# Will this change to a Trainium2 kernel pass its check?

The kernel runs 3 model parts in a row (pe, gru, lumina) on the 8 cores of one Trainium2 chip. It is written with Tile and Bass and kept as a source tree under src/, which a build step joins into one file. The check builds it, runs it in the instruction-level simulator with the race detector on, and compares the outputs with a reference. The source before the change passes.

## The change

~~~diff
--- a/src/pe/attention.py
+++ b/src/pe/attention.py
@@ -2,55 +2,45 @@
 from src.common import attend
 from src.common.warm import warm
 from src.pe import config as c
-from src.pe.qkv import BIAS, count
+from src.pe.qkv import BIAS, count, group
 AF = mybir.ActivationFunctionType
 ALU = mybir.AluOpType
 AX = mybir.AxisListType
 BLOCKS = (0, 256, 512, 768, 1024)
 Q, PER = 256, 5
-PAIRS, THREE = (6, 0, 4), 10
 FLOOR, UNSAFE = 2.0**-60, 2.0**-58
 def head(h):
     return slice(64 * h, 64 * h + 64)
-def group(row):
-    return max(g for g, (at, _) in enumerate(c.GROUPS) if at <= row)
 def pair_of(n):
-    if n < THREE:
-        return (0, 4)[n % 2], n - 2
-    return PAIRS[(n - THREE) % 3], n - 3 if n > THREE else -1
+    return (0, 4)[n % 2]
 def scores(nc, a, t, s, turns, n):
-    b, (pair, before) = n // PER, pair_of(n)
-    units = (2 * group(BLOCKS[b]) + 1, 2 * group(256 * (n % PER)))
-    s.ex.wait(nc.tensor, before + 1)
+    b = n // PER
+    units = (group("Q", BLOCKS[b]), group("K", 256 * (n % PER)))
+    s.ex.wait(nc.tensor, n - 1)
     s.ro.wait(nc.tensor, max(count(turns, "dve", "kq", m) for m in units))
     if n == 0:
         s.ht.wait(nc.tensor, 10)
     if n == 1:
-        s.t1.wait(nc.tensor, max(count(turns, "dve", "kq", m) for m in (2, 4)))
-    if n == THREE:
-        s.t1.wait(nc.tensor, count(turns, "dve", "kq", 5))
-        s.vv.wait(nc.tensor, 5)
+        s.t1.wait(nc.tensor, max(count(turns, "dve", "kq", m) for m in (1, 2)))
     q = slice(BLOCKS[b], BLOCKS[b] + Q)
     for kt in range(2):
         j = 2 * (n % PER) + kt
         for h in range(2):
-            last = nc.tensor.matmul(a.bank(pair + h, Q, at=Q * kt), lhsT=t["K"][head(h), 128 * j : 128 * j + 128], rhs=t["Q"][head(h), q], start=True, stop=True, skip_group_check=True)
+            last = nc.tensor.matmul(a.bank(pair_of(n) + h, Q, at=Q * kt), lhsT=t["K"][head(h), 128 * j : 128 * j + 128], rhs=t["Q"][head(h), q], start=True, stop=True, skip_group_check=True)
     s.st2.up(last)
 def exponentials(nc, a, t, s, n):
-    u = group(BLOCKS[n // PER])
+    u = group("Q", BLOCKS[n // PER]) // 2
     s.bd.wait(nc.scalar, u + 1)
     s.st2.wait(nc.scalar, n + 1)
     s.po.wait(nc.scalar, n - 2)
-    s.ex.up(nc.scalar.activation(t["PT"][:, n % 3, :], a.bank(pair_of(n)[0], 1024), AF.Exp, bias=t["ksm"][:, BIAS + u : BIAS + u + 1], scale=c.SCALE))
+    s.ex.up(nc.scalar.activation(t["PT"][:, n % 3, :], a.bank(pair_of(n), 1024), AF.Exp, bias=t["ksm"][:, BIAS + u : BIAS + u + 1], scale=c.SCALE))
 def weigh(nc, a, t, s, turns, n):
     b = n // PER
     s.ex.wait(nc.tensor, n + 1)
     if n % PER == 0:
         s.nd.wait(nc.tensor, 2 * b - 2)
-    if n == 0:
-        s.nk.wait(nc.tensor, count(turns, "dve", "XY", 4))
-    if n == PER:
-        s.t1.wait(nc.tensor, count(turns, "dve", "kq", 3))
+    if n in (0, PER):
+        s.nk.wait(nc.tensor, count(turns, "dve", "XY", 4 if n == 0 else 1))
     s.vv.wait(nc.tensor, min(n + 1, 5))
     for kt in range(2):
         j = 2 * (n % PER) + kt
@@ -102,17 +92,4 @@
     s.fm.up(v.tensor_reduce(out=t["fm"][0:1, 6:7], in_=a.bank(0, 128, rows=slice(0, 1)), axis=AX.X, op=ALU.min))
     s.fm.wait(v, 7)
     s.fg.up(v.tensor_scalar(t["flag"][:, :], t["fm"][0:1, 6:7], UNSAFE, None, ALU.is_le))
-def programs(nc, a, t, k, s, turns, late):
-    steps = PER * len(BLOCKS)
-    for n in range(2):
-        scores(nc, a, t, s, turns, n)
-    for n in range(steps):
-        if n + 2 < steps:
-            scores(nc, a, t, s, turns, n + 2)
-        exponentials(nc, a, t, s, n)
-        weigh(nc, a, t, s, turns, n)
-        late(n)
-        if n % PER == PER - 1:
-            divide(nc, a, t, k, s, n // PER)
-    report(nc, a, t, s)
 
--- a/src/pe/attention_true_max.py
+++ b/src/pe/attention_true_max.py
@@ -1,7 +1,7 @@
 from concourse import mybir
 from src.common import attend
 from src.pe import config as c
-from src.pe.attention import BLOCKS, PAIRS, PER, Q, head, slots
+from src.pe.attention import BLOCKS, PER, Q, head, pair_of, slots
 AF = mybir.ActivationFunctionType
 CHUNKS = ((0, 512), (512, 512), (1024, 256))
 LABEL = "scores_beyond_the_bound"
@@ -29,7 +29,7 @@
 def block(nc, a, t, b):
     q, bank = slice(BLOCKS[b], BLOCKS[b] + Q), 2 + b % 2
     for n in range(PER):
-        pair = PAIRS[n % 3]
+        pair = pair_of(n)
         for kt in range(2):
             j = 2 * n + kt
             for h in range(2):
--- a/src/pe/config.py
+++ b/src/pe/config.py
@@ -6,5 +6,5 @@
 FIRST = 512
 G, E = 96, 64
 STEPS, SEQ = 6, 16
-GROUPS = ((0, 256), (256, 512), (768, 512))
+GROUPS = {"K": ((0, 256), (256, 512), (768, 512)), "Q": ((0, 512), (512, 256), (768, 512))}
 
--- a/src/pe/front.py
+++ b/src/pe/front.py
@@ -4,15 +4,17 @@
 from src.lumina import load as l_load
 from src.lumina import mod
 from src.pe import attention, attention_true_max, ln_a, load, proj, qkv
-PE = """H6 M H6 T0 H2 T1 H1 T2 B K0 T3 Q0 T4 x0 V0 T5 c0 c1 T6 c2 c3 K1 T7 T8 c4 c5 y0 T9 x1 k0 q0
-        K2 k1 V1 x2 k2"""
-ACT = "T0 T1 W T2 B K0 T3 Q0 T4 V0 T5 c0 c1 T6 c2 c3 K1 T7 T8 c4 c5 T9 K2 V1"
+def names(op, *numbers):
+    return " ".join(f"{op}{n}" for n in numbers)
+LAST = attention.PER * len(attention.BLOCKS)
+PE = """H6 M H6 T0 H2 T1 H1 T2 B K0 T3 T4 x0 V0 Q0 T5 c0 c1 T6 c2 c3 K1 T7 T8 c4 c5 y0 T9 x1 k0 q0 K2 k1 V1 x2 k2
+        s0 V2 s1 s2 w0 V3 s3 w1 s4 w2 V4 s5 w3 s6 w4 Q1 s7 w5 s8 w6 y1 s9 w7 q1 Q2a s10 w8 Q2b s11 w9 s12 w10 y2
+        s13 w11 q2 """ + " ".join(f"s{n + 2} w{n}" for n in range(12, LAST - 2)) + f" w{LAST - 2} w{LAST - 1}"
+ACT = "T0 T1 W T2 B K0 T3 T4 V0 Q0 T5 c0 c1 T6 c2 c3 K1 T7 T8 c4 c5 T9 K2 V1 e0 V2 e1 e2 V3 e3 V4 e4 e5 Q1 e6 e7 e8 e9 Q2 " + names("e", *range(10, LAST))
 DVE = """S0 G0 S1 N0 G1 S2 N1 G2 A W N2 S3 G3 S4 N3 G4 S5 N4 G5 x0 S6 N5 G6 X0 S7 N6 G7 S8 N7 G8 S9 N8 G9 y0 N9
-         x1 Y0 X1 k0 q0 k1 x2 X2 Z0 k2"""
-POOL = "R0 R1 R2 R3 R4 D0 R5 D1 R6 D2 R7 D3 R8 D4 D5 R9"
-LATE = (("V2 Q1a", "V2", ""), ("Q1b V3", "Q1 V3", "y1"), ("y1 V4 q1", "V4", "Y1 q1 Z1"), ("", "", ""), ("Q2a", "", ""),
-        ("Q2b", "Q2", "y2"), ("y2", "", "Y2 Z2"), ("q2", "", "q2"))
-TURNS = Turns(**{e: " ".join([p, *(step[i] for step in LATE)]) for i, (e, p) in enumerate((("pe", PE), ("act", ACT), ("dve", DVE)))})
+         x1 Y0 X1 k0 q0 x2 X2 Z0 k1 k2 d0 y1 Y1 Z1 q1 d1 y2 Y2 Z2 q2 d2 d3 d4"""
+POOL = "R0 R1 R2 R3 R4 D0 R5 D1 R6 D2 R7 D3 R8 R9 D4 D5"
+TURNS = Turns(pe=PE, act=ACT, dve=DVE)
 UNIT = {"K": 0, "Q": 1, "k": 0, "q": 1, "x": 0, "y": 1, "X": 0, "Y": 1}
 def section(tc, a, t, k, ins, stream):
     nc, tk = tc.nc, {}
@@ -34,9 +36,11 @@
             elif op == "c":
                 qkv.table_block(nc, a, t, k, s, i)
             elif op == "V":
-                qkv.values(nc, a, t, s, i)
+                qkv.values(nc, a, t, s, TURNS, i)
             elif op in "KQ":
                 qkv.project(nc, a, t, s, TURNS, m, part)
+            elif op in "sw":
+                (attention.scores if op == "s" else attention.weigh)(nc, a, t, s, TURNS, i)
             else:
                 qkv.rotate(nc, a, t, k, s, TURNS, m)
     def act(order):
@@ -46,11 +50,13 @@
             elif op == "T":
                 ln_a.evacuate(nc, a, t, s, i)
             elif op == "B":
-                ln_a.store_biases(nc, a, t, s, stream, tk)
+                ln_a.store_biases(nc, a, t, s)
             elif op == "c":
                 qkv.store_block(nc, a, t, s, i)
             elif op == "V":
                 qkv.store_values(nc, a, t, s, i)
+            elif op == "e":
+                attention.exponentials(nc, a, t, s, i)
             else:
                 qkv.add_bias(nc, a, t, s, TURNS, 2 * i + UNIT[op])
     def dve(order):
@@ -72,6 +78,8 @@
                 qkv.maximum(nc, a, t, s, TURNS, m)
             elif op == "Z":
                 qkv.bound(nc, t, s, TURNS, i)
+            elif op == "d":
+                attention.divide(nc, a, t, k, s, i)
             else:
                 qkv.combine(nc, a, t, s, TURNS, m)
     def pool(order):
@@ -80,9 +88,6 @@
                 ln_a.rstd(nc, t, k, s, i)
             else:
                 qkv.duplicate(nc, t, s, stream, tk, i)
-    def late(n):
-        for engine, order in zip((pe, act, dve), LATE[n] if n < len(LATE) else ()):
-            engine(order)
     done = {}
     a.used.clear()
     attention_true_max.expect_to_skip(tc)
@@ -91,18 +96,19 @@
         tk.update(load.first(nc, t, ins, stream))
         tk.update(load.second(nc, t, s, ins, stream, tk))
         tk.update(l_load.modulation(nc, t, ins, stream))
+        tk.update(load.rows(nc, t, ins, stream))
         pool(POOL)
         pe(PE)
         mod.silu(nc, a, t, s)
         nc.scalar.preload_act_table_set("natural_log_exp_and_others")
         act(ACT)
         dve(DVE)
-        attention.programs(nc, a, t, k, s, TURNS, late)
+        attention.report(nc, a, t, s)
         s.vv.wait(nc.sync, 5)
         s.ro.wait(nc.sync, 6)
         tk["w_mod"].append(l_load.w_mod(nc, t, ins, stream, 2))
         tk["w_down"] = load.down(nc, t, ins, stream, 1)
-        proj.fold_scale(nc, t, s, stream, tk)
+        proj.fold_scale(nc, t, s, stream, tk, qkv.count(TURNS, "dve", "kq", 4))
         close(nc, a, s, done, "dve act pe pool", [(s.fg, ["flag", "send"])])
     return tk
 
--- a/src/pe/ln_a.py
+++ b/src/pe/ln_a.py
@@ -8,22 +8,20 @@
     s.vec.up(nc.vector.tensor_copy(t["gain"][:, :], t["gb_a"][:, 0, :]))
 def biases(nc, a, t, s, stream, tk):
     pe = nc.tensor
-    for ticket in [tk["gb"][1]] + tk["w"] + [tk["bv"]]:
+    for ticket in [tk["gb"][1]] + tk["w"] + tk["b"]:
         stream.need(pe, ticket)
-    b_a = t["gb_a"][:, 1, :]
+    b_a, one = t["gb_a"][:, 1, :], t["ones"][0:1, 0:1]
     for m in range(2):
         for ch in range(c.K):
-            pe.matmul(a.bank(5, 1, at=m), lhsT=t["wraw"][:, m, ch, :], rhs=b_a[:, ch : ch + 1], start=ch == 0, stop=ch == c.K - 1)
+            pe.matmul(a.bank(5, 1, at=m), lhsT=t["wraw"][:, m, ch, :], rhs=b_a[:, ch : ch + 1], start=ch == 0, stop=False)
+        pe.matmul(a.bank(5, 1, at=m), lhsT=t["braw"][:, m, :], rhs=one, start=False, stop=True)
     row = a.bank(5, 128, rows=slice(0, 1), at=64)
     for ch in range(c.K):
         pe.matmul(row, lhsT=b_a[:, ch : ch + 1], rhs=t["wraw"][:, 2, ch, :], start=ch == 0, stop=False)
-    s.bm.up(pe.matmul(row, lhsT=t["ones"][0:1, 0:1], rhs=t["bvraw"][:, :], start=False, stop=True))
-def store_biases(nc, a, t, s, stream, tk):
-    for ticket in tk["bqk"]:
-        stream.need(nc.scalar, ticket)
+    s.bm.up(pe.matmul(row, lhsT=one, rhs=t["braw"][:, 2, :], start=False, stop=True))
+def store_biases(nc, a, t, s):
     s.bm.wait(nc.scalar, 1)
-    for m in range(2):
-        s.be.up(nc.scalar.activation(t["beff"][:, m : m + 1], a.bank(5, 1, at=m), AF.Identity, bias=t["bqk"][:, m : m + 1]))
+    nc.scalar.copy(t["beff"][:, 0:2], a.bank(5, 2))
     s.be.up(nc.scalar.copy(t["bvrow"][:, :], a.bank(5, 128, rows=slice(0, 1), at=64)))
 def scale_weights(nc, t, s, stream, tk, eng, chunks):
     s.vec.wait(eng, 1)
--- a/src/pe/load.py
+++ b/src/pe/load.py
@@ -16,8 +16,7 @@
         if i in (4, 5):
             k["cs"] += rope.load(stream, sp, ins[("pe_cos", "pe_sin")[i - 4]], t["csrow"], i - 4, ((0, 4), (512, 4), (1024, 2)))
     k["gb"] = [stream.load(act, t["gb_a"][:, j, :], ins[name].rearrange("(p j) -> p j", j=8)) for j, name in enumerate(("pe_g_a", "pe_b_a"))]
-    k["bqk"] = [stream.load(act, t["bqk"][:, j : j + 1], ins[name].rearrange("(p o) -> p o", o=1)) for j, name in enumerate(("pe_b_q", "pe_b_k"))]
-    k["bv"] = stream.load(act, t["bvraw"][:, :], ins["pe_b_v"][:].partition_broadcast(1))
+    k["b"] = [stream.load(act, t["braw"][:, j, :], ins[name][:].partition_broadcast(1)) for j, name in enumerate(("pe_b_q", "pe_b_k", "pe_b_v"))]
     return k
 def own_rows(nc, t, ins, pid):
     g = ins["pe_x"][c.FIRST :, :].rearrange("(t s) d -> t s d", t=c.STEPS)
@@ -27,21 +26,25 @@
         nc.sync.dma_start(out=t["xo_e"][64 * n : 64 * n + 64, :], in_=ins["pe_x"][bass.ds(pid * 64, 64), 512 * n : 512 * n + 512])
 def second(nc, t, s, ins, stream, tk):
     k = {}
-    for ticket in tk["w"] + tk["cs"] + tk["gb"] + tk["bqk"] + [tk["bv"]]:
+    for ticket in tk["w"] + tk["cs"] + tk["gb"] + tk["b"]:
         stream.need(nc.sync, ticket)
     k["vec"] = [stream.load(nc.sync, t["vrow"][row : row + n, :], ins[name].rearrange("(c p) -> c p", p=128)) for name, row, n in VECS]
+    k["ls_a"] = row(nc, t, ins, stream, 0)
     w_o, w_up = (ins[n].rearrange("(c p) n -> p c n", p=128) for n in ("pe_w_o", "pe_w_up"))
     k["w_o"] = [stream.load(nc.sync, t["w_o"][:, 4 * m : 4 * m + 4, :], w_o[:, 4 * m : 4 * m + 4, :]) for m in range(2)]
     for half in range(2):
         k["w_up", half] = [stream.load(nc.sync, t[f"w_up{half}"][:, 2 * m : 2 * m + 2, :], w_up[:, 2 * m : 2 * m + 2, 2048 * half : 2048 * half + 2048]) for m in range(4)]
     k["b_o"] = stream.load(nc.sync, t["b_o"][:, :], ins["pe_b_o"][:].partition_broadcast(1))
-    k["bc"] = [stream.load(nc.sync, t["bc_g"][:, j, :], ins[name][:].partition_broadcast(128)) for j, name in enumerate(BC)]
-    k["bc_e"] = []
+    s.hr.wait(nc.sync, c.TILES)
+    return k
+def row(nc, t, ins, stream, j):
+    return stream.load(nc.sync, t["bc_g"][:, j, :], ins[BC[j]][:].partition_broadcast(128))
+def rows(nc, t, ins, stream):
+    k = {"bc": [row(nc, t, ins, stream, j) for j in (1, 2)], "bc_e": []}
     for n in range(2):
         for ticket in k["bc"]:
             stream.need(nc.sync, ticket)
         k["bc_e"].append(stream.load(nc.sync, t["bc_e"][64 * n : 64 * n + 64, :, :], t["bc_g"][64 * n : 64 * n + 64, 1:3, 512 * n : 512 * n + 512]))
-    s.hr.wait(nc.sync, c.TILES)
     return k
 def down(nc, t, ins, stream, part):
     w = ins["pe_w_down"].rearrange("(c p) n -> p c n", p=128)
--- a/src/pe/plan.py
+++ b/src/pe/plan.py
@@ -15,7 +15,6 @@
     "w_o": ("C", 0, (128, 8, 1024), BF),
     "vec": ("D", 3136, (128, 48), F32),
     "gain": ("D", 3328, (128, 8), F32),
-    "bqk": ("D", 3872, (128, 2), BF),
     "gb_a": ("D", 3424, (128, 2, 8), BF),
     "mv": ("D", 3456, (128, 16, 2), F32),
     "rs": ("D", 3584, (128, 16), F32),
@@ -32,7 +31,7 @@
     "csdup": ("D", 19456, (128, 2, 10, 128), BF),
     "V": ("D", 14336, (128, 10, 192), BF),
     "bvrow": ("D", 18176, (1, 128), BF),
-    "bvraw": ("D", 18432, (1, 128), BF),
+    "braw": ("D", 28672, (1, 3, 128), BF),
     "sq0": ("D", 25600, (128, 512), BF),
     "sq1": ("D", 26624, (128, 512), BF),
     "rope_tmp": ("D", 32768, (128, 2, 512), BF),
--- a/src/pe/proj.py
+++ b/src/pe/proj.py
@@ -7,14 +7,14 @@
     return t["bc_" + own][0 : OWN[own], i + 1 if own == "g" else i, :]
 def place(a, own, n=0):
     return a.bank(n, rows=slice(0, 96)) if own == "g" else a.bank(2)
-def fold_scale(nc, t, s, stream, tk):
-    s.ro.wait(nc.gpsimd, 6)
-    stream.need(nc.gpsimd, tk["bc"][0])
+def fold_scale(nc, t, s, stream, tk, ready):
+    s.ro.wait(nc.gpsimd, ready)
+    stream.need(nc.gpsimd, tk["ls_a"])
     for ch in range(c.K):
         stream.need(nc.gpsimd, tk["w_o"][ch // 4])
         s.wo.up(nc.gpsimd.tensor_tensor(out=t["w_o"][:, ch, :], in0=t["w_o"][:, ch, :], in1=t["bc_g"][:, 0, :], op=ALU.mult))
 def prepare(nc, t, s, stream, tk):
-    for ticket in [tk["b_o"], tk["bc"][0]]:
+    for ticket in (tk["b_o"], tk["ls_a"]):
         stream.need(nc.vector, ticket)
     s.pp.up(nc.vector.tensor_tensor(out=t["lb_o"][:, :], in0=t["bc_g"][0:1, 0, :], in1=t["b_o"][:, :], op=ALU.mult))
 def seed(nc, a, t, k, s):
--- a/src/pe/qkv.py
+++ b/src/pe/qkv.py
@@ -5,13 +5,13 @@
 ALU = mybir.AluOpType
 AX = mybir.AxisListType
 OPS = ("KQ", "kq", "xy", "XY")
-BANK = (2, 3, 2, 3, 2, 7)
-TURN_BANK = (4, 5, 4, 3, 5, 7)
-BEFORE = {2: 0, 3: 1, 4: 2}
-TURN_BEFORE = {2: 0, 4: 1}
+BANK = (2, 3, 2, 6, 2, 7)
+TURN_BANK = (4, 5, 4, 6, 7, 7)
 def unit(m):
-    at, n = c.GROUPS[m // 2]
-    return (0 if m % 2 else 1), at, n, "Q" if m % 2 else "K"
+    name = "Q" if m % 2 else "K"
+    return (0 if m % 2 else 1), *c.GROUPS[name][m // 2], name
+def group(name, row):
+    return 2 * max(g for g, (at, _) in enumerate(c.GROUPS[name]) if at <= row) + (name == "Q")
 def count(turns, engine, ops, m):
     return turns(engine, ops, ops[m % 2], m // 2)
 def duplicate(nc, t, s, stream, tk, x):
@@ -26,7 +26,7 @@
     j, at, w, tile = block(x)
     s.cd.wait(nc.tensor, x + 1)
     s.cs.wait(nc.tensor, x - 1)
-    s.be.wait(nc.tensor, 3)
+    s.be.wait(nc.tensor, 1)
     for n in range(w):
         last = rope.transpose(nc, t["csdup"], j, tile + n, w, n, k.ident, a.bank(4 + x % 2, 128 * w))
     s.ct.up(last)
@@ -38,33 +38,35 @@
     col, at, n, _ = unit(m)
     s.ws.wait(nc.tensor, 8)
     s.ht.wait(nc.tensor, (at + n) // 128)
-    if m in BEFORE:
-        s.nk.wait(nc.tensor, count(turns, "dve", "XY", BEFORE[m]))
-    else:
-        s.vv.wait(nc.tensor, 4 if m == 5 else 0)
+    if m in (2, 4):
+        s.nk.wait(nc.tensor, count(turns, "dve", "XY", m - 2))
+    s.vv.wait(nc.tensor, {3: 5, 5: 4}.get(m, 0))
     for ch in range(4 if part == "b" else 0, 4 if part == "a" else c.K):
         last = nc.tensor.matmul(a.bank(BANK[m], n), lhsT=t["wqkv"][:, col, ch, :], rhs=t["hT"][:, ch, at : at + n], start=ch == 0, stop=ch == c.K - 1, skip_group_check=True)
     if part != "a":
         s.pj.up(last)
 def add_bias(nc, a, t, s, turns, m):
     col, at, n, _ = unit(m)
-    s.be.wait(nc.scalar, 2)
+    s.be.wait(nc.scalar, 1)
     s.pj.wait(nc.scalar, count(turns, "pe", "KQ", m))
     s.qb.up(nc.scalar.activation(t["qk0"][:, col, at : at + n], a.bank(BANK[m], n), AF.Identity, bias=t["beff"][:, col : col + 1]))
 def rotate(nc, a, t, k, s, turns, m):
     col, at, n, _ = unit(m)
     s.qb.wait(nc.tensor, count(turns, "act", "KQ", m))
     s.cs.wait(nc.tensor, 6)
-    if m in TURN_BEFORE:
-        s.t1.wait(nc.tensor, count(turns, "dve", "kq", TURN_BEFORE[m]))
+    if m == 2:
+        s.t1.wait(nc.tensor, count(turns, "dve", "kq", 0))
+    elif m == 4:
+        s.vv.wait(nc.tensor, 2)
     elif m in (3, 5):
         s.nk.wait(nc.tensor, count(turns, "dve", "XY", m))
     s.rt.up(nc.tensor.matmul(a.bank(TURN_BANK[m], n), lhsT=k.rot, rhs=t["qk0"][:, col, at : at + n], start=True, stop=True, skip_group_check=True))
 def combine(nc, a, t, s, turns, m):
     col, at, n, name = unit(m)
     cols, turn = slice(at, at + n), count(turns, "dve", "kq", m)
-    q, tmp = t["qk0"][:, col, cols], t["rope_tmp"][:, m % 2, 0:n]
+    q, tmp = t["qk0"][:, col, cols], t["rope_tmp"][:, turn % 2, 0:n]
     s.cs.wait(nc.vector, 6)
+    s.ro.wait(nc.vector, turn - 2)
     s.rt.wait(nc.vector, count(turns, "pe", "kq", m))
     s.t1.up(nc.vector.tensor_tensor(out=tmp, in0=a.bank(TURN_BANK[m], n), in1=t["sinT"][:, cols], op=ALU.mult))
     s.qc.up(nc.vector.tensor_tensor(out=q, in0=q, in1=t["cosT"][:, cols], op=ALU.mult))
@@ -101,10 +103,12 @@
     step(last)
     step(v.tensor_tensor(out=x[:, LARGER + 2 - n : LARGER + 2], in0=x[:, first : first + n], in1=x[:, OTHER : OTHER + n], op=ALU.max))
     s.bd.up(v.tensor_scalar(x[:, BIAS + u : BIAS + u + 1], x[:, LARGER + 1 : LARGER + 2], x[:, LARGER : LARGER + 1], -c.SCALE * c.HEAD / 2 * MARGIN, ALU.add, ALU.mult))
-def values(nc, a, t, s, v):
+def values(nc, a, t, s, turns, v):
+    if v == 3:
+        s.t1.wait(nc.tensor, count(turns, "dve", "kq", 4))
     s.ws.wait(nc.tensor, 8)
     s.ht.wait(nc.tensor, 2 * v + 2)
-    s.be.wait(nc.tensor, 3)
+    s.be.wait(nc.tensor, 1)
     s.vv.wait(nc.tensor, v - 1)
     for i in range(2):
         ps = a.bank(6 + v % 2, 128, at=128 * i)
~~~

## Review

The change reorders PE, ACT and DVE streams, moves bias rows to a new tile braw at D 28672, and changes banks and waits. What does src/pe/plan.py place in region D around offsets 28672 to 29440, and which tiles lie there?

~~~text
$ cat -n src/pe/plan.py | sed -n '1,80p'
1	from src.common.arena import BF, F32, I32
2	PLAN = {
3	    "x": ("A", 0, (128, 10, 1024), BF),
4	    "hT": ("A", 20480, (128, 8, 1280), BF),
5	    "wraw": ("A", 40960, (128, 3, 8, 128), BF),
6	    "wqkv": ("A", 47104, (128, 3, 8, 128), BF),
7	    "hrow0": ("A", 53248, (128, 1024), BF),
8	    "hrow1": ("A", 55296, (128, 1024), BF),
9	    "hrow2": ("D", 30720, (128, 1024), BF),
10	    "qk0": ("A", 57344, (128, 2, 1280), BF),
11	    "csrow": ("A", 62464, (128, 2, 10, 32), BF),
12	    "w_down": ("A", 0, (128, 32, 1024), BF),
13	    "w_up0": ("B", 0, (128, 8, 2048), BF),
14	    "w_up1": ("B", 32768, (128, 8, 2048), BF),
15	    "w_o": ("C", 0, (128, 8, 1024), BF),
16	    "vec": ("D", 3136, (128, 48), F32),
17	    "gain": ("D", 3328, (128, 8), F32),
18	    "bqk": ("D", 3872, (128, 2), BF),
19	    "gb_a": ("D", 3424, (128, 2, 8), BF),
20	    "mv": ("D", 3456, (128, 16, 2), F32),
21	    "rs": ("D", 3584, (128, 16), F32),
22	    "beff": ("D", 3648, (128, 4), F32),
23	    "raw": ("D", 3680, (128, 2, 12), F32),
24	    "ksm": ("D", 3360, (128, 16), F32),
25	    "fm": ("D", 3808, (128, 8), F32),
26	    "flag": ("D", 3840, (1, 1), I32),
27	    "fmx": ("D", 2912, (128, 2, 3), F32),
28	    "cosT": ("D", 4096, (128, 1280), BF),
29	    "sinT": ("D", 6656, (128, 1280), BF),
30	    "Q": ("D", 9216, (128, 1280), BF),
31	    "K": ("D", 11776, (128, 1280), BF),
32	    "csdup": ("D", 19456, (128, 2, 10, 128), BF),
33	    "V": ("D", 14336, (128, 10, 192), BF),
34	    "bvrow": ("D", 18176, (1, 128), BF),
35	    "bvraw": ("D", 18432, (1, 128), BF),
36	    "sq0": ("D", 25600, (128, 512), BF),
37	    "sq1": ("D", 26624, (128, 512), BF),
38	    "rope_tmp": ("D", 32768, (128, 2, 512), BF),
39	    "PT": ("D", 19456, (128, 3, 1024), BF),
40	    "nmx": ("D", 27648, (128, 10, 2), BF),
41	    "nmT": ("D", 28160, (128, 256), BF),
42	    "rc": ("D", 30720, (128, 2, 256), F32),
43	    "cl": ("D", 61440, (128, 2, 256), F32),
44	    "send": ("D", 34816, (128, 8, 160), BF),
45	    "recv": ("D", 37376, (128, 8, 160), BF),
46	    "xo_g": ("D", 39936, (96, 1024), BF),
47	    "xo_e": ("D", 41984, (128, 512), BF),
48	    "bc_g": ("D", 43008, (128, 3, 1024), BF),
49	    "b_o": ("D", 49152, (1, 1024), BF),
50	    "bc_e": ("D", 53248, (128, 2, 512), BF),
51	    "xb_g": ("D", 55296, (96, 1024), F32),
52	    "xb_e": ("D", 59392, (128, 512), F32),
53	    "h2T": ("D", 61440, (128, 8, 160), BF),
54	    "ones": ("D", 64000, (128, 128), BF),
55	    "vrow": ("D", 64256, (48, 128), BF),
56	    "hid": ("D", 4096, (128, 32, 160), BF),
57	    "lb_o": ("D", 19456, (1, 1024), BF),
58	    "bb_g": ("D", 19456, (96, 1024), F32),
59	    "bb_e": ("D", 23552, (128, 512), F32),
60	    "h2_g": ("D", 25600, (96, 1024), BF),
61	    "h2_e": ("D", 27648, (128, 512), BF),
62	    "y_g": ("D", 28672, (96, 1024), BF),
63	    "y_e": ("D", 30720, (128, 512), BF),
64	}
~~~

The change rewrites banks, waits and counts in src/pe/qkv.py. Which banks, semaphores and waits does the file use before the change, in projection and rotation?

~~~text
$ cat -n src/pe/qkv.py | sed -n '1,80p'
1	from concourse import mybir
2	from src.common import rope
3	from src.pe import config as c
4	AF = mybir.ActivationFunctionType
5	ALU = mybir.AluOpType
6	AX = mybir.AxisListType
7	OPS = ("KQ", "kq", "xy", "XY")
8	BANK = (2, 3, 2, 3, 2, 7)
9	TURN_BANK = (4, 5, 4, 3, 5, 7)
10	BEFORE = {2: 0, 3: 1, 4: 2}
11	TURN_BEFORE = {2: 0, 4: 1}
12	def unit(m):
13	    at, n = c.GROUPS[m // 2]
14	    return (0 if m % 2 else 1), at, n, "Q" if m % 2 else "K"
15	def count(turns, engine, ops, m):
16	    return turns(engine, ops, ops[m % 2], m // 2)
17	def duplicate(nc, t, s, stream, tk, x):
18	    stream.need(nc.gpsimd, tk["cs"][x])
19	    j, _, w, tile = block(x)
20	    for h in range(2):
21	        last = rope.duplicate(nc, t["csrow"], t["csdup"], slice(tile, tile + w), j, h)
22	    s.cd.up(last)
23	def block(x):
24	    return x // 3, *((0, 4, 0), (512, 4, 4), (1024, 2, 8))[x % 3]
25	def table_block(nc, a, t, k, s, x):
26	    j, at, w, tile = block(x)
27	    s.cd.wait(nc.tensor, x + 1)
28	    s.cs.wait(nc.tensor, x - 1)
29	    s.be.wait(nc.tensor, 3)
30	    for n in range(w):
31	        last = rope.transpose(nc, t["csdup"], j, tile + n, w, n, k.ident, a.bank(4 + x % 2, 128 * w))
32	    s.ct.up(last)
33	def store_block(nc, a, t, s, x):
34	    j, at, w, _ = block(x)
35	    s.ct.wait(nc.scalar, x + 1)
36	    s.cs.up(nc.scalar.copy(t[("cosT", "sinT")[j]][:, at : at + 128 * w], a.bank(4 + x % 2, 128 * w)))
37	def project(nc, a, t, s, turns, m, part=""):
38	    col, at, n, _ = unit(m)
39	    s.ws.wait(nc.tensor, 8)
40	    s.ht.wait(nc.tensor, (at + n) // 128)
41	    if m in BEFORE:
42	        s.nk.wait(nc.tensor, count(turns, "dve", "XY", BEFORE[m]))
43	    else:
44	        s.vv.wait(nc.tensor, 4 if m == 5 else 0)
45	    for ch in range(4 if part == "b" else 0, 4 if part == "a" else c.K):
46	        last = nc.tensor.matmul(a.bank(BANK[m], n), lhsT=t["wqkv"][:, col, ch, :], rhs=t["hT"][:, ch, at : at + n], start=ch == 0, stop=ch == c.K - 1, skip_group_check=True)
47	    if part != "a":
48	        s.pj.up(last)
49	def add_bias(nc, a, t, s, turns, m):
50	    col, at, n, _ = unit(m)
51	    s.be.wait(nc.scalar, 2)
52	    s.pj.wait(nc.scalar, count(turns, "pe", "KQ", m))
53	    s.qb.up(nc.scalar.activation(t["qk0"][:, col, at : at + n], a.bank(BANK[m], n), AF.Identity, bias=t["beff"][:, col : col + 1]))
54	def rotate(nc, a, t, k, s, turns, m):
55	    col, at, n, _ = unit(m)
56	    s.qb.wait(nc.tensor, count(turns, "act", "KQ", m))
57	    s.cs.wait(nc.tensor, 6)
58	    if m in TURN_BEFORE:
59	        s.t1.wait(nc.tensor, count(turns, "dve", "kq", TURN_BEFORE[m]))
60	    elif m in (3, 5):
61	        s.nk.wait(nc.tensor, count(turns, "dve", "XY", m))
62	    s.rt.up(nc.tensor.matmul(a.bank(TURN_BANK[m], n), lhsT=k.rot, rhs=t["qk0"][:, col, at : at + n], start=True, stop=True, skip_group_check=True))
63	def combine(nc, a, t, s, turns, m):
64	    col, at, n, name = unit(m)
65	    cols, turn = slice(at, at + n), count(turns, "dve", "kq", m)
66	    q, tmp = t["qk0"][:, col, cols], t["rope_tmp"][:, m % 2, 0:n]
67	    s.cs.wait(nc.vector, 6)
68	    s.rt.wait(nc.vector, count(turns, "pe", "kq", m))
69	    s.t1.up(nc.vector.tensor_tensor(out=tmp, in0=a.bank(TURN_BANK[m], n), in1=t["sinT"][:, cols], op=ALU.mult))
70	    s.qc.up(nc.vector.tensor_tensor(out=q, in0=q, in1=t["cosT"][:, cols], op=ALU.mult))
71	    s.qc.wait(nc.vector, turn)
72	    s.ro.up(nc.vector.tensor_tensor(out=t[name][:, cols], in0=q, in1=tmp, op=ALU.add))
73	MARGIN = 1 + 1 / 64
74	K_ALL, Q_UNITS, OTHER, BIAS, LARGER = 3, 4, 8, 11, 14
75	def square(nc, t, s, turns, m):
76	    col, at, n, _ = unit(m)
77	    q = t["qk0"][:, col, at : at + n]
78	    s.qb.wait(nc.vector, count(turns, "act", "KQ", m))
79	    if m > 1:
80	        s.nr.wait(nc.vector, count(turns, "pe", "xy", m - 2))
~~~

The second part of src/pe/qkv.py holds the norm, maximum, bound and value code. Which slots and waits do these functions use, and which of them depend on unit order?

~~~text
$ cat -n src/pe/qkv.py | sed -n '80,140p'
80	        s.nr.wait(nc.vector, count(turns, "pe", "xy", m - 2))
81	    s.sq.up(nc.vector.tensor_tensor(out=t[f"sq{m % 2}"][:, 0:n], in0=q, in1=q, op=ALU.mult))
82	def norms(nc, a, t, k, s, turns, m):
83	    n = unit(m)[2]
84	    s.sq.wait(nc.tensor, count(turns, "dve", "xy", m))
85	    s.nr.up(nc.tensor.matmul(a.bank(BANK[m], n), lhsT=k.head_mean, rhs=t[f"sq{m % 2}"][:, 0:n], start=True, stop=True, skip_group_check=True))
86	def maximum(nc, a, t, s, turns, m):
87	    n, at = unit(m)[2], (Q_UNITS if m % 2 else 0) + m // 2
88	    s.nr.wait(nc.vector, count(turns, "pe", "xy", m))
89	    s.nk.up(nc.vector.tensor_reduce(out=t["ksm"][:, at : at + 1], in_=a.bank(BANK[m], n), axis=AX.X, op=ALU.max))
90	def bound(nc, t, s, turns, u):
91	    v, x = nc.vector, t["ksm"]
92	    s.nk.wait(v, count(turns, "dve", "XY", 2 * u + 1))
93	    step = lambda inst: s.kb.wait(v, s.kb.up(inst))
94	    first = K_ALL if u == 0 else Q_UNITS + u
95	    n = Q_UNITS + u + 1 - first
96	    if u == 0:
97	        s.nk.wait(v, max(count(turns, "dve", "XY", m) for m in (0, 2, 4)))
98	        step(v.tensor_reduce(out=x[:, K_ALL : K_ALL + 1], in_=x[:, 0:3], axis=AX.X, op=ALU.max))
99	    for h in range(2):
100	        last = v.tensor_copy(x[64 * h : 64 * h + 64, OTHER : OTHER + n], x[64 - 64 * h : 128 - 64 * h, first : first + n])
101	    step(last)
102	    step(v.tensor_tensor(out=x[:, LARGER + 2 - n : LARGER + 2], in0=x[:, first : first + n], in1=x[:, OTHER : OTHER + n], op=ALU.max))
103	    s.bd.up(v.tensor_scalar(x[:, BIAS + u : BIAS + u + 1], x[:, LARGER + 1 : LARGER + 2], x[:, LARGER : LARGER + 1], -c.SCALE * c.HEAD / 2 * MARGIN, ALU.add, ALU.mult))
104	def values(nc, a, t, s, v):
105	    s.ws.wait(nc.tensor, 8)
106	    s.ht.wait(nc.tensor, 2 * v + 2)
107	    s.be.wait(nc.tensor, 3)
108	    s.vv.wait(nc.tensor, v - 1)
109	    for i in range(2):
110	        ps = a.bank(6 + v % 2, 128, at=128 * i)
111	        for ch in range(c.K):
112	            nc.tensor.matmul(ps, lhsT=t["hT"][:, ch, 128 * (2 * v + i) : 128 * (2 * v + i) + 128], rhs=t["wqkv"][:, 2, ch, :], start=ch == 0, stop=False)
113	        last = nc.tensor.matmul(ps, lhsT=t["ones"][0:1, :], rhs=t["bvrow"][:, :], start=False, stop=True)
114	    s.pv.up(last)
115	def store_values(nc, a, t, s, v):
116	    s.pv.wait(nc.scalar, v + 1)
117	    out = t["V"][:, 2 * v : 2 * v + 2, :].rearrange("p n (x d) -> p n x d", x=3)[:, :, 0::2, :]
118	    s.vv.up(nc.scalar.copy(out, a.bank(6 + v % 2, 256).rearrange("p (n x d) -> p n x d", n=2, x=2)))
~~~

The change rewrites the streams of src/pe/front.py. How are the streams dispatched?

~~~text
$ cat -n src/pe/front.py | sed -n '1,80p'
1	from src.common.sems import Sems, close
2	from src.common.turns import Turns, steps
3	from src.common.warm import warm
4	from src.lumina import load as l_load
5	from src.lumina import mod
6	from src.pe import attention, attention_true_max, ln_a, load, proj, qkv
7	PE = """H6 M H6 T0 H2 T1 H1 T2 B K0 T3 Q0 T4 x0 V0 T5 c0 c1 T6 c2 c3 K1 T7 T8 c4 c5 y0 T9 x1 k0 q0
8	        K2 k1 V1 x2 k2"""
9	ACT = "T0 T1 W T2 B K0 T3 Q0 T4 V0 T5 c0 c1 T6 c2 c3 K1 T7 T8 c4 c5 T9 K2 V1"
10	DVE = """S0 G0 S1 N0 G1 S2 N1 G2 A W N2 S3 G3 S4 N3 G4 S5 N4 G5 x0 S6 N5 G6 X0 S7 N6 G7 S8 N7 G8 S9 N8 G9 y0 N9
11	         x1 Y0 X1 k0 q0 k1 x2 X2 Z0 k2"""
12	POOL = "R0 R1 R2 R3 R4 D0 R5 D1 R6 D2 R7 D3 R8 D4 D5 R9"
13	LATE = (("V2 Q1a", "V2", ""), ("Q1b V3", "Q1 V3", "y1"), ("y1 V4 q1", "V4", "Y1 q1 Z1"), ("", "", ""), ("Q2a", "", ""),
14	        ("Q2b", "Q2", "y2"), ("y2", "", "Y2 Z2"), ("q2", "", "q2"))
15	TURNS = Turns(**{e: " ".join([p, *(step[i] for step in LATE)]) for i, (e, p) in enumerate((("pe", PE), ("act", ACT), ("dve", DVE)))})
16	UNIT = {"K": 0, "Q": 1, "k": 0, "q": 1, "x": 0, "y": 1, "X": 0, "Y": 1}
17	def section(tc, a, t, k, ins, stream):
18	    nc, tk = tc.nc, {}
19	    s = Sems(tc, "pf", own="ws fg fin", pe="bm tr ct pj rt nr pv st2 po fl qt", act="be ht cs qb vv ex ln qs",
20	             dve="vec st ag hr t1 qc ro sq nk kb bd cl fm rc nd", pool="ve rs wo cd")
21	    def pe(order):
22	        for op, i, part in steps(order):
23	            m = 2 * i + UNIT.get(op, 0)
24	            if op == "M":
25	                mod.turn_cond(nc, a, t, k, s, stream, tk)
26	            elif op == "T":
27	                ln_a.transpose(nc, a, t, k, s, i)
28	            elif op == "B":
29	                ln_a.biases(nc, a, t, s, stream, tk)
30	            elif op == "H":
31	                warm(nc, a, t, i, 7)
32	            elif op in "xy":
33	                qkv.norms(nc, a, t, k, s, TURNS, m)
34	            elif op == "c":
35	                qkv.table_block(nc, a, t, k, s, i)
36	            elif op == "V":
37	                qkv.values(nc, a, t, s, i)
38	            elif op in "KQ":
39	                qkv.project(nc, a, t, s, TURNS, m, part)
40	            else:
41	                qkv.rotate(nc, a, t, k, s, TURNS, m)
42	    def act(order):
43	        for op, i, _ in steps(order):
44	            if op == "W":
45	                ln_a.scale_weights(nc, t, s, stream, tk, nc.scalar, range(4))
46	            elif op == "T":
47	                ln_a.evacuate(nc, a, t, s, i)
48	            elif op == "B":
49	                ln_a.store_biases(nc, a, t, s, stream, tk)
50	            elif op == "c":
51	                qkv.store_block(nc, a, t, s, i)
52	            elif op == "V":
53	                qkv.store_values(nc, a, t, s, i)
54	            else:
55	                qkv.add_bias(nc, a, t, s, TURNS, 2 * i + UNIT[op])
56	    def dve(order):
57	        for op, i, _ in steps(order):
58	            m = 2 * i + UNIT.get(op, 0)
59	            if op == "S":
60	                ln_a.stats(nc, t, s, stream, tk, i)
61	            elif op == "G":
62	                ln_a.aggregate(nc, t, s, i)
63	            elif op == "N":
64	                ln_a.normalize(nc, t, s, i)
65	            elif op == "A":
66	                ln_a.gain(nc, t, s, stream, tk)
67	            elif op == "W":
68	                ln_a.scale_weights(nc, t, s, stream, tk, nc.vector, range(4, 8))
69	            elif op in "xy":
70	                qkv.square(nc, t, s, TURNS, m)
71	            elif op in "XY":
72	                qkv.maximum(nc, a, t, s, TURNS, m)
73	            elif op == "Z":
74	                qkv.bound(nc, t, s, TURNS, i)
75	            else:
76	                qkv.combine(nc, a, t, s, TURNS, m)
77	    def pool(order):
78	        for op, i, _ in steps(order):
79	            if op == "R":
80	                ln_a.rstd(nc, t, k, s, i)
~~~

The change removes attention.programs and alters the waits of scores, exponentials and weigh. Which banks and semaphores do these functions and divide use?

~~~text
$ cat -n src/pe/attention.py | sed -n '1,80p'
1	from concourse import mybir
2	from src.common import attend
3	from src.common.warm import warm
4	from src.pe import config as c
5	from src.pe.qkv import BIAS, count
6	AF = mybir.ActivationFunctionType
7	ALU = mybir.AluOpType
8	AX = mybir.AxisListType
9	BLOCKS = (0, 256, 512, 768, 1024)
10	Q, PER = 256, 5
11	PAIRS, THREE = (6, 0, 4), 10
12	FLOOR, UNSAFE = 2.0**-60, 2.0**-58
13	def head(h):
14	    return slice(64 * h, 64 * h + 64)
15	def group(row):
16	    return max(g for g, (at, _) in enumerate(c.GROUPS) if at <= row)
17	def pair_of(n):
18	    if n < THREE:
19	        return (0, 4)[n % 2], n - 2
20	    return PAIRS[(n - THREE) % 3], n - 3 if n > THREE else -1
21	def scores(nc, a, t, s, turns, n):
22	    b, (pair, before) = n // PER, pair_of(n)
23	    units = (2 * group(BLOCKS[b]) + 1, 2 * group(256 * (n % PER)))
24	    s.ex.wait(nc.tensor, before + 1)
25	    s.ro.wait(nc.tensor, max(count(turns, "dve", "kq", m) for m in units))
26	    if n == 0:
27	        s.ht.wait(nc.tensor, 10)
28	    if n == 1:
29	        s.t1.wait(nc.tensor, max(count(turns, "dve", "kq", m) for m in (2, 4)))
30	    if n == THREE:
31	        s.t1.wait(nc.tensor, count(turns, "dve", "kq", 5))
32	        s.vv.wait(nc.tensor, 5)
33	    q = slice(BLOCKS[b], BLOCKS[b] + Q)
34	    for kt in range(2):
35	        j = 2 * (n % PER) + kt
36	        for h in range(2):
37	            last = nc.tensor.matmul(a.bank(pair + h, Q, at=Q * kt), lhsT=t["K"][head(h), 128 * j : 128 * j + 128], rhs=t["Q"][head(h), q], start=True, stop=True, skip_group_check=True)
38	    s.st2.up(last)
39	def exponentials(nc, a, t, s, n):
40	    u = group(BLOCKS[n // PER])
41	    s.bd.wait(nc.scalar, u + 1)
42	    s.st2.wait(nc.scalar, n + 1)
43	    s.po.wait(nc.scalar, n - 2)
44	    s.ex.up(nc.scalar.activation(t["PT"][:, n % 3, :], a.bank(pair_of(n)[0], 1024), AF.Exp, bias=t["ksm"][:, BIAS + u : BIAS + u + 1], scale=c.SCALE))
45	def weigh(nc, a, t, s, turns, n):
46	    b = n // PER
47	    s.ex.wait(nc.tensor, n + 1)
48	    if n % PER == 0:
49	        s.nd.wait(nc.tensor, 2 * b - 2)
50	    if n == 0:
51	        s.nk.wait(nc.tensor, count(turns, "dve", "XY", 4))
52	    if n == PER:
53	        s.t1.wait(nc.tensor, count(turns, "dve", "kq", 3))
54	    s.vv.wait(nc.tensor, min(n + 1, 5))
55	    for kt in range(2):
56	        j = 2 * (n % PER) + kt
57	        for h in range(2):
58	            last = nc.tensor.matmul(a.bank(2 + b % 2, Q, at=Q * h), lhsT=t["V"][:, j, 64 * h : 64 * h + 128], rhs=t["PT"][:, n % 3, 512 * h + Q * kt : 512 * h + Q * kt + Q],
59	                                    start=j == 0 and h == 0, stop=j == c.TILES - 1, skip_group_check=True)
60	    s.po.up(last)
61	def slots(t, b, h):
62	    at = BLOCKS[b]
63	    if at < c.FIRST:
64	        return t["send"][head(h), at // 64 : at // 64 + 4, c.G :], lambda x: x.rearrange("p (r i) -> p r i", r=4)
65	    step = (at - c.FIRST) // 128
66	    out = t["send"][head(h), :, 0 : c.G].rearrange("p r (t i) -> p t r i", t=6)[:, step : step + 2, :, :]
67	    return out, lambda x: x.rearrange("p (t r i) -> p t r i", t=2, r=8)
68	def divide(nc, a, t, k, s, b):
69	    v, bank, last = nc.vector, 2 + b % 2, b + 1 == len(BLOCKS)
70	    s.po.wait(v, PER * b + PER)
71	    cl, rc = t["cl"][:, b % 2, :], t["rc"][:, b % 2, :]
72	    for h in range(2):
73	        s.cl.up(v.tensor_scalar(cl[head(h)], a.bank(bank, Q, rows=head(1 - h), at=Q * h), FLOOR, None, ALU.max))
74	    s.cl.wait(v, 2 * b + 2)
75	    s.fm.up(v.tensor_reduce(out=t["fm"][:, b : b + 1], in_=cl, axis=AX.X, op=ALU.min))
76	    if last:
77	        s.cl.wait(nc.scalar, 2 * b + 2)
78	        s.rc.wait(nc.scalar, b - 1)
79	        s.nd.wait(nc.scalar, 2 * b - 2)
80	        s.ln.wait(nc.scalar, s.ln.up(attend.log_sums(nc, cl, rc)))
~~~

The change touches biases and store_biases of src/pe/ln_a.py. Which banks, semaphores and tiles do the layer norm functions use?

~~~text
$ cat -n src/pe/ln_a.py | sed -n '1,80p'
1	from concourse import mybir
2	from src.common import norm
3	from src.pe import config as c
4	AF = mybir.ActivationFunctionType
5	ALU = mybir.AluOpType
6	def gain(nc, t, s, stream, tk):
7	    stream.need(nc.vector, tk["gb"][0])
8	    s.vec.up(nc.vector.tensor_copy(t["gain"][:, :], t["gb_a"][:, 0, :]))
9	def biases(nc, a, t, s, stream, tk):
10	    pe = nc.tensor
11	    for ticket in [tk["gb"][1]] + tk["w"] + [tk["bv"]]:
12	        stream.need(pe, ticket)
13	    b_a = t["gb_a"][:, 1, :]
14	    for m in range(2):
15	        for ch in range(c.K):
16	            pe.matmul(a.bank(5, 1, at=m), lhsT=t["wraw"][:, m, ch, :], rhs=b_a[:, ch : ch + 1], start=ch == 0, stop=ch == c.K - 1)
17	    row = a.bank(5, 128, rows=slice(0, 1), at=64)
18	    for ch in range(c.K):
19	        pe.matmul(row, lhsT=b_a[:, ch : ch + 1], rhs=t["wraw"][:, 2, ch, :], start=ch == 0, stop=False)
20	    s.bm.up(pe.matmul(row, lhsT=t["ones"][0:1, 0:1], rhs=t["bvraw"][:, :], start=False, stop=True))
21	def store_biases(nc, a, t, s, stream, tk):
22	    for ticket in tk["bqk"]:
23	        stream.need(nc.scalar, ticket)
24	    s.bm.wait(nc.scalar, 1)
25	    for m in range(2):
26	        s.be.up(nc.scalar.activation(t["beff"][:, m : m + 1], a.bank(5, 1, at=m), AF.Identity, bias=t["bqk"][:, m : m + 1]))
27	    s.be.up(nc.scalar.copy(t["bvrow"][:, :], a.bank(5, 128, rows=slice(0, 1), at=64)))
28	def scale_weights(nc, t, s, stream, tk, eng, chunks):
29	    s.vec.wait(eng, 1)
30	    for ticket in tk["w"]:
31	        stream.need(eng, ticket)
32	    for ch in chunks:
33	        out, w, g = t["wqkv"][:, :, ch, :], t["wraw"][:, :, ch, :], t["gain"][:, ch : ch + 1]
34	        if eng is nc.scalar:
35	            s.ws.up(eng.activation(out, w, AF.Copy, scale=g))
36	        else:
37	            s.ws.up(eng.tensor_scalar(out, w, g, None, ALU.mult))
38	def stats(nc, t, s, stream, tk, i):
39	    stream.need(nc.vector, tk["x", i])
40	    raw = t["raw"][:, i % 2, :]
41	    for j in range(2):
42	        s.st.up(nc.vector.bn_stats(out=raw[:, 6 * j : 6 * j + 6], in_=t["x"][:, i, 512 * j : 512 * j + 512]))
43	def aggregate(nc, t, s, i):
44	    s.st.wait(nc.vector, 2 * i + 2)
45	    s.ag.up(nc.vector.bn_aggr(out=t["mv"][:, i, :], in_=t["raw"][:, i % 2, :]))
46	def rstd(nc, t, k, s, i):
47	    s.ag.wait(nc.gpsimd, i + 1)
48	    s.rs.up(norm.rstd(nc, t["mv"][:, i, 1:2], t["rs"][:, i : i + 1], k.mhalf[:, 0:1], c.EPS, s.ve))
49	def normalize(nc, t, s, i):
50	    s.rs.wait(nc.vector, i + 1)
51	    s.tr.wait(nc.vector, i - 2)
52	    s.hr.up(norm.normalize(nc, t[f"hrow{i % 3}"][:, :], t["x"][:, i, :], t["mv"][:, i, 0:1], t["rs"][:, i : i + 1]))
53	def transpose(nc, a, t, k, s, i):
54	    s.hr.wait(nc.tensor, i + 1)
55	    s.ht.wait(nc.tensor, i - 1)
56	    ps, h = a.bank_bf(i % 2), t[f"hrow{i % 3}"]
57	    for ch in range(c.K):
58	        last = nc.tensor.transpose(ps[:, 128 * ch : 128 * ch + 128], h[:, ch :: c.K], k.ident)
59	    s.tr.up(last)
60	def evacuate(nc, a, t, s, i):
61	    s.tr.wait(nc.scalar, i + 1)
62	    ps = a.bank_bf(i % 2).rearrange("p (c r) -> p c r", c=c.K)
63	    s.ht.up(nc.scalar.copy(t["hT"][:, :, 128 * i : 128 * i + 128], ps))
~~~

The change moves row loads and splits the bc tickets in src/pe/load.py. In which order and on which queues do the loads stand before the change?

~~~text
$ cat -n src/pe/load.py | sed -n '1,60p'
1	from concourse import bass
2	from src.common import rope
3	from src.pe import config as c
4	VECS = (("pe_g_m", 0, 8), ("pe_b_m", 8, 8), ("pe_b_up", 16, 32))
5	BC = ("pe_ls_a", "pe_ls_m", "pe_b_down")
6	def first(nc, t, ins, stream):
7	    k = {"w": [], "cs": []}
8	    sp, act = nc.sync, nc.scalar
9	    x = ins["pe_x"].rearrange("(n p) d -> p n d", p=128)
10	    weights = {1: (1, "pe_w_k"), 2: (0, "pe_w_q"), 3: (2, "pe_w_v")}
11	    for i in range(c.TILES):
12	        k["x", i] = stream.load(sp, t["x"][:, i, :], x[:, i, :])
13	        if i in weights:
14	            m, name = weights[i]
15	            k["w"].append(stream.load(sp, t["wraw"][:, m, :, :], ins[name].rearrange("(p j) n -> p j n", j=8)))
16	        if i in (4, 5):
17	            k["cs"] += rope.load(stream, sp, ins[("pe_cos", "pe_sin")[i - 4]], t["csrow"], i - 4, ((0, 4), (512, 4), (1024, 2)))
18	    k["gb"] = [stream.load(act, t["gb_a"][:, j, :], ins[name].rearrange("(p j) -> p j", j=8)) for j, name in enumerate(("pe_g_a", "pe_b_a"))]
19	    k["bqk"] = [stream.load(act, t["bqk"][:, j : j + 1], ins[name].rearrange("(p o) -> p o", o=1)) for j, name in enumerate(("pe_b_q", "pe_b_k"))]
20	    k["bv"] = stream.load(act, t["bvraw"][:, :], ins["pe_b_v"][:].partition_broadcast(1))
21	    return k
22	def own_rows(nc, t, ins, pid):
23	    g = ins["pe_x"][c.FIRST :, :].rearrange("(t s) d -> t s d", t=c.STEPS)
24	    for s in range(c.STEPS):
25	        nc.sync.dma_start(out=t["xo_g"][16 * s : 16 * s + 16, :], in_=g[s, bass.ds(pid * 16, 16), :])
26	    for n in range(2):
27	        nc.sync.dma_start(out=t["xo_e"][64 * n : 64 * n + 64, :], in_=ins["pe_x"][bass.ds(pid * 64, 64), 512 * n : 512 * n + 512])
28	def second(nc, t, s, ins, stream, tk):
29	    k = {}
30	    for ticket in tk["w"] + tk["cs"] + tk["gb"] + tk["bqk"] + [tk["bv"]]:
31	        stream.need(nc.sync, ticket)
32	    k["vec"] = [stream.load(nc.sync, t["vrow"][row : row + n, :], ins[name].rearrange("(c p) -> c p", p=128)) for name, row, n in VECS]
33	    w_o, w_up = (ins[n].rearrange("(c p) n -> p c n", p=128) for n in ("pe_w_o", "pe_w_up"))
34	    k["w_o"] = [stream.load(nc.sync, t["w_o"][:, 4 * m : 4 * m + 4, :], w_o[:, 4 * m : 4 * m + 4, :]) for m in range(2)]
35	    for half in range(2):
36	        k["w_up", half] = [stream.load(nc.sync, t[f"w_up{half}"][:, 2 * m : 2 * m + 2, :], w_up[:, 2 * m : 2 * m + 2, 2048 * half : 2048 * half + 2048]) for m in range(4)]
37	    k["b_o"] = stream.load(nc.sync, t["b_o"][:, :], ins["pe_b_o"][:].partition_broadcast(1))
38	    k["bc"] = [stream.load(nc.sync, t["bc_g"][:, j, :], ins[name][:].partition_broadcast(128)) for j, name in enumerate(BC)]
39	    k["bc_e"] = []
40	    for n in range(2):
41	        for ticket in k["bc"]:
42	            stream.need(nc.sync, ticket)
43	        k["bc_e"].append(stream.load(nc.sync, t["bc_e"][64 * n : 64 * n + 64, :, :], t["bc_g"][64 * n : 64 * n + 64, 1:3, 512 * n : 512 * n + 512]))
44	    s.hr.wait(nc.sync, c.TILES)
45	    return k
46	def down(nc, t, ins, stream, part):
47	    w = ins["pe_w_down"].rearrange("(c p) n -> p c n", p=128)
48	    return [stream.load(nc.sync, t["w_down"][:, 4 * m : 4 * m + 4, :], w[:, 4 * m : 4 * m + 4, :]) for m in range(4 * part, 4 * part + 4)]
~~~

The diff of plan.py puts braw at D 28672; the listing has nmT start at 28160 and hrow2 at 30720. Open hazards: braw overlap with other phases, bank 6 and 7 reuse, be counts, tickets bc, PE order cycles. The order of emission decides what comes first on each queue. What do lines 80 to 107 of src/pe/front.py place before and after the streams?

~~~text
$ cat -n src/pe/front.py | sed -n '80,115p'
80	                ln_a.rstd(nc, t, k, s, i)
81	            else:
82	                qkv.duplicate(nc, t, s, stream, tk, i)
83	    def late(n):
84	        for engine, order in zip((pe, act, dve), LATE[n] if n < len(LATE) else ()):
85	            engine(order)
86	    done = {}
87	    a.used.clear()
88	    attention_true_max.expect_to_skip(tc)
89	    with tc.tile_critical(name="pe_front", done=done):
90	        tk.update(l_load.cond(nc, t, ins, stream))
91	        tk.update(load.first(nc, t, ins, stream))
92	        tk.update(load.second(nc, t, s, ins, stream, tk))
93	        tk.update(l_load.modulation(nc, t, ins, stream))
94	        pool(POOL)
95	        pe(PE)
96	        mod.silu(nc, a, t, s)
97	        nc.scalar.preload_act_table_set("natural_log_exp_and_others")
98	        act(ACT)
99	        dve(DVE)
100	        attention.programs(nc, a, t, k, s, TURNS, late)
101	        s.vv.wait(nc.sync, 5)
102	        s.ro.wait(nc.sync, 6)
103	        tk["w_mod"].append(l_load.w_mod(nc, t, ins, stream, 2))
104	        tk["w_down"] = load.down(nc, t, ins, stream, 1)
105	        proj.fold_scale(nc, t, s, stream, tk)
106	        close(nc, a, s, done, "dve act pe pool", [(s.fg, ["flag", "send"])])
107	    return tk
~~~

How does src/common/sems.py count, wait and close?

~~~text
$ cat -n src/common/sems.py | sed -n '1,45p'
1	ENGINES = {"pe": "tensor", "act": "scalar", "dve": "vector", "pool": "gpsimd"}
2	class Sem:
3	    def __init__(self, tc, name):
4	        self.sem = tc.alloc_semaphore(name)
5	        self.n = self.base = 0
6	        self.seen = {}
7	    def rebase(self):
8	        self.base = self.n
9	        return self
10	    def count(self):
11	        return self.n - self.base
12	    def up(self, inst, by=1):
13	        inst.then_inc(self.sem, by)
14	        self.n += by
15	        return self.count()
16	    def wait(self, engine, value):
17	        key = str(engine.engine)
18	        value += self.base
19	        if value > self.base and value > self.seen.get(key, 0):
20	            engine.wait_ge(self.sem, value)
21	            self.seen[key] = value
22	class Sems:
23	    banks = {}
24	    @classmethod
25	    def start(cls):
26	        cls.banks.clear()
27	    def __init__(self, tc, section, own="", **by_engine):
28	        for name in own.split():
29	            setattr(self, name, Sem(tc, f"{section}_{name}"))
30	        for engine, names in by_engine.items():
31	            bank = self.banks.setdefault(engine, [])
32	            for i, name in enumerate(names.split()):
33	                if i == len(bank):
34	                    bank.append(Sem(tc, f"{engine}_{i}"))
35	                assert not hasattr(self, name), name
36	                setattr(self, name, bank[i].rebase())
37	def close(nc, a, s, done, engines, early=(), dram=(), most=None, late=()):
38	    named = [n for _, names in early for n in names]
39	    for sem, names in early:
40	        done[(sem.sem, sem.n)] = a.whole(*names)
41	    if most:
42	        done[(most.sem, most.n)] = a.touched(*named, *late)
43	    for e in engines.split():
44	        s.fin.up(getattr(nc, ENGINES[e]).drain(fusable=True))
45	    done[(s.fin.sem, s.fin.n)] = (a.whole(*late) if most else a.touched(*named)) + list(dram)
~~~

The new streams contain parts Q2a and Q2b and operations s, w, e and d. How does src/common/turns.py parse a step and count the turn of a unit?

~~~text
$ cat -n src/common/turns.py | sed -n '1,15p'
1	def steps(program):
2	    for step in program.split():
3	        part = step[-1] if step[-1] in "ab" and len(step) > 1 else ""
4	        yield step[0], int(step[1 : len(step) - len(part)] or 0), part
5	class Turns:
6	    def __init__(self, **programs):
7	        self.programs = {e: list(steps(p)) for e, p in programs.items()}
8	    def __call__(self, engine, ops, op, number):
9	        n = 0
10	        for o, i, part in self.programs[engine]:
11	            if o in ops and part != "a":
12	                n += 1
13	                if (o, i) == (op, number):
14	                    return n
15	        raise KeyError((engine, op, number))
~~~

The tickets bc and bc_e moved behind the modulation loads. Readers of bc_g rows 1 and 2 and bc_e need an order. Where in src/pe are bc() rows read, and which needs stand before them?

~~~text
$ grep -rnE 'bc\(|need\(|tk\[f|tickets|xb_|bb_' src/pe
src/pe/proj.py:5:def bc(t, own, name):
src/pe/proj.py:12:    stream.need(nc.gpsimd, tk["bc"][0])
src/pe/proj.py:14:        stream.need(nc.gpsimd, tk["w_o"][ch // 4])
src/pe/proj.py:18:        stream.need(nc.vector, ticket)
src/pe/proj.py:42:    s.xc.up(nc.scalar.copy(t["xb_" + own][:, 512 * n : 512 * n + 512], place(a, own, n)))
src/pe/mlp.py:15:            stream.need(pe, ticket)
src/pe/mlp.py:27:        stream.need(nc.tensor, tk["w_down"][m // 4])
src/pe/mlp.py:39:    tmp = t["bb_" + own][:, cols]
src/pe/mlp.py:40:    s.fy.up(nc.vector.tensor_tensor(out=tmp, in0=a.bank(2 + n if own == "g" else 6, rows=rows), in1=bc(t, own, "ls_m")[:, cols], op=ALU.mult))
src/pe/mlp.py:42:    s.y.up(nc.vector.tensor_tensor(out=t["y_" + own][:, cols], in0=t["xb_" + own][:, cols], in1=tmp, op=ALU.add))
src/pe/plan.py:51:    "xb_g": ("D", 55296, (96, 1024), F32),
src/pe/plan.py:52:    "xb_e": ("D", 59392, (128, 512), F32),
src/pe/plan.py:58:    "bb_g": ("D", 19456, (96, 1024), F32),
src/pe/plan.py:59:    "bb_e": ("D", 23552, (128, 512), F32),
src/pe/ln_m.py:11:        stream.need(nc.tensor, ticket)
src/pe/ln_m.py:49:    s.hr.up(norm.normalize(nc, t["h2_" + own][:, :], t["xb_" + own][:, :], mv(t, own)[:, 0:1], rs(t, own)))
src/pe/ln_m.py:84:        s.bb.up(nc.vector.tensor_tensor(out=t["bb_" + own][:, :], in0=bc(t, own, "ls_m"), in1=bc(t, own, "b_down"), op=ALU.mult))
src/pe/ln_m.py:88:        s.xm.up(nc.vector.tensor_tensor(out=t["xb_" + own][:, :], in0=t["xb_" + own][:, :], in1=t["bb_" + own][:, :], op=ALU.add))
src/pe/ln_a.py:7:    stream.need(nc.vector, tk["gb"][0])
src/pe/ln_a.py:12:        stream.need(pe, ticket)
src/pe/ln_a.py:23:        stream.need(nc.scalar, ticket)
src/pe/ln_a.py:31:        stream.need(eng, ticket)
src/pe/ln_a.py:39:    stream.need(nc.vector, tk["x", i])
src/pe/load.py:31:        stream.need(nc.sync, ticket)
src/pe/load.py:42:            stream.need(nc.sync, ticket)
src/pe/qkv.py:18:    stream.need(nc.gpsimd, tk["cs"][x])
~~~

The grep shows bc() read in src/pe/ln_m.py line 84 and mlp.py line 40, and no need for bc_e in src/pe. What guards line 84, and which rows does it read?

~~~text
$ cat -n src/pe/ln_m.py | sed -n '55,88p'
55	            ps = a.bank_bf(4 + ch // 5, 96, at=128 * (ch % 5))
56	            last = nc.tensor.transpose(ps, h[:, 128 * ch : 128 * ch + 128], k.ident[0:96, 0:96])
57	            if ch in (4, 7):
58	                s.tr.up(last)
59	    else:
60	        s.fo.wait(nc.tensor, 1)
61	        for j in range(4):
62	            last = nc.tensor.transpose(a.bank_bf(3 - j // 2, 128, at=128 * (j % 2)), h[:, 128 * j : 128 * j + 128], k.ident)
63	            if j % 2:
64	                s.tr.up(last)
65	def scale(nc, t, s, eng, ch, out, ps):
66	    g, b = t["vec"][:, ch : ch + 1], t["vec"][:, 8 + ch : 9 + ch]
67	    if eng is nc.scalar:
68	        s.h2.up(eng.activation(out, ps, AF.Identity, bias=b, scale=g))
69	    else:
70	        s.h2.up(eng.tensor_scalar(out, ps, g, b, ALU.mult, ALU.add))
71	def store(nc, a, t, s, eng, own):
72	    on_act = eng is nc.scalar
73	    s.vec.wait(eng, 1)
74	    s.tr.wait(eng, 2 * ORDER[own] if on_act else 2 * ORDER[own] - 1)
75	    if own == "g":
76	        for ch in range(5, 8) if on_act else range(5):
77	            scale(nc, t, s, eng, ch, t["h2T"][:, ch, 0:96], a.bank_bf(4 + ch // 5, 96, at=128 * (ch % 5)))
78	    else:
79	        for j in range(2, 4) if on_act else range(2):
80	            for f in range(2):
81	                scale(nc, t, s, eng, 4 * f + j, t["h2T"][:, 4 * f + j, 96:160], a.bank_bf(3 - j // 2, 64, at=128 * (j % 2) + 64 * f))
82	def prepare(nc, t, s):
83	    for own in "ge":
84	        s.bb.up(nc.vector.tensor_tensor(out=t["bb_" + own][:, :], in0=bc(t, own, "ls_m"), in1=bc(t, own, "b_down"), op=ALU.mult))
85	def residual(nc, t, s):
86	    s.bb.wait(nc.vector, 2)
87	    for own in "ge":
88	        s.xm.up(nc.vector.tensor_tensor(out=t["xb_" + own][:, :], in0=t["xb_" + own][:, :], in1=t["bb_" + own][:, :], op=ALU.add))
~~~

ln_m.py line 84 reads the bc rows without a ticket, and line 86 guards residual. The order before line 84 stays open. The placement of the gru and lumina tiles against braw was not printed either. Does the changed kernel pass the check?

## Verdict

1. The change puts attention steps into the PE, ACT and DVE streams, cuts Q as 512, 256, 512, and moves banks, bias rows and bc loads.
2. Bank 6: project m=3 waits vv 5, so V4 is stored; q1 waits for Y1. Bank 7: k2 waits vv 2, values 3 waits for t1 of k2, project m=5 waits vv 4, q2 waits for Y2.
3. Score banks: s0 waits ht 10, s1 waits t1 of q0 and k1 (banks 5 and 4), later steps wait ex n-1 for the pair of n-2. Sum banks: w0 waits for X2 (bank 2), w5 for Y0 (bank 3), w10, w15 and w20 for nd.
4. Orders: Q1 on PE precedes s7, and on ACT follows e5, which needs s6's predecessor s5. Q2b precedes s11, e10 follows Q2. d0 needs w4, y1 on PE comes after w6. No cycle was found.
5. rope_tmp alternates by turn, with ro turn-2. The be count is 1 from one ACT copy, after the beff copy.
6. braw, D 28672 to 29440, lies between nmT and hrow2; y_g comes later.
7. Open and weighed most: bc_e has no reader's ticket in the lines read. It now loads later, still before w_mod part 2; its order before ln_m.py line 84 is likely kept by later waits of the sync queue.

Forecast: passes.

## The check

~~~text
tile_stack_pe_gru_lumina.py: 50 modules, 2187 lines
Relative error of output 0 in the simulator: 3.135e-03
Relative error of output 1 in the simulator: 4.560e-03
Relative error of output 2 in the simulator: 5.020e-03
1 passed
~~~

## What the pass rests on

The check printed 1 passed, so the changed kernel passes, but that does not show whether bc_e before ln_m.py line 84 is ordered by design. The wait added to values for v == 3 is the new guard of bank 7 between k2's turn and V3. Does the kernel fail when just this wait is taken away?

The wait on t1 in qkv.values for v == 3 holds V3's matmuls back until combine k2 on DVE has read its rotated product from bank 7. Other PE waits before V3 reach t1 3 and ro 3 (s1), nk 4 (w0) and vv 2, each of which DVE or ACT can meet before k2's multiply. Without it V3 can write bank 7 while DVE reads it, so the race detector likely reports a data race there.

~~~diff
--- a/src/pe/qkv.py
+++ b/src/pe/qkv.py
@@ -104,8 +104,6 @@
     step(v.tensor_tensor(out=x[:, LARGER + 2 - n : LARGER + 2], in0=x[:, first : first + n], in1=x[:, OTHER : OTHER + n], op=ALU.max))
     s.bd.up(v.tensor_scalar(x[:, BIAS + u : BIAS + u + 1], x[:, LARGER + 1 : LARGER + 2], x[:, LARGER : LARGER + 1], -c.SCALE * c.HEAD / 2 * MARGIN, ALU.add, ALU.mult))
 def values(nc, a, t, s, turns, v):
-    if v == 3:
-        s.t1.wait(nc.tensor, count(turns, "dve", "kq", 4))
     s.ws.wait(nc.tensor, 8)
     s.ht.wait(nc.tensor, 2 * v + 2)
     s.be.wait(nc.tensor, 1)
~~~

Likely a PsumBankConflict: the race detector should name a PE matmul of values, writing bank 7 in the pair banks67, against the DVE tensor_tensor in combine that reads the same bank for k2.

~~~text
tile_stack_pe_gru_lumina.py: 50 modules, 2185 lines
E   concourse.bass_interp.WorkerRaceCondition: Worker process crashed during simulation: 1 (exit code 1), 2 (exit code 1), 3 (exit code 1), 4 (exit code 1), 5 (exit code 1), 6 (exit code 1), 7 (exit code 1), 8 (exit code 1)
E   Worker 1 raised bass_rust.PsumBankConflict: PSUM bank conflict (core 0): PE WRITE(banks67) and the earlier DVE READ(banks67) both use PSUM bank 7, partitions 0-31, and nothing orders them: the earlier instruction is DVE instruction #91 and engine PE is only synchronized with DVE instructions through #90. Two engines may not access one 2048-byte PSUM bank within the same 32-partition quadrant at the same time, reads included and whether or not their bytes overlap (here partitions 0-127 on DVE and 0-127 on PE): the bank is one single-ported RAM per partition and the hardware does not arbitrate. On trn2 the NEFF runs to completion and NRT reports TRAINIUM_NC_ERROR_TYPE_PSUM_COLLISION (NRT_EXEC_COMPLETED_WITH_ERR, code 1004), a colliding read can return corrupted data and a colliding Activation or DVE write is mostly dropped; measured for every pairing of a PE write, an Activation read or write and a DVE read or write in one block, clean across quadrants and across banks. Order the two with a semaphore wait, or put them on different banks. (neuron-cc's scheduler fences such pairs, in
E   Prior Instruction I-1304 : DVE TensorTensor wait:S[pe_4]>=4 out=[dt.bfloat16@timed_kernel/rope_tmp_140_set:[[1024, 128], [1, 512]]] in=[dt.float32@banks67_set+512:[[1024, 128], [1, 512]], dt.bfloat16@timed_kernel/sinT_131_set+768:[[1280, 128], [1, 512]]] op=AluOpType.mult  update:S[dve_4]++1 layer=timed_kernel
E   Current Instruction I-749 :  PE Matmult out=[dt.float32@banks67_set+512:[[1024, 128], [1, 128]]] in=[dt.bfloat16@timed_kernel/wqkv_109_set+2048:[[3072, 128], [1, 128]], dt.bfloat16@timed_kernel/hT_107_set+768:[[10240, 128], [1, 128]]] start_tensor_calc=True stop_tensor_calc=False tile_size=(128, 128) tile_position=(0, 0)  layer=timed_kernel
E   Prior READ AP: PhysicalAccessPattern(ap=[[1024, 128], [1, 512]], offset=512, dtype=dt.float32, dynamic_ap_info=None, memref='banks67', memsetref='banks67_set', shape_register=None, bass_ap=None)
E   Current WRITE AP: PhysicalAccessPattern(ap=[[1024, 128], [1, 128]], offset=512, dtype=dt.float32, dynamic_ap_info=None, memref='banks67', memsetref='banks67_set', shape_register=None, bass_ap=None)
E   Prior Instruction Traceback:
E     File "test_sim_stack_pe_gru_lumina.py", line 1161, in test_tile_stack_pe_gru_lumina
E       _rtest()
E     File "test_sim_stack_pe_gru_lumina.py", line 867, in test_tile_stack_pe_gru_lumina
E       _ret = tile_stack_pe_gru_lumina_kernel(tc, ins, outs)
E     File "src/main.py:8, in tile_stack_pe_gru_lumina_kernel
E       schedule__run(tc, ins, outs)
E     File "src/schedule.py:40, in schedule__run
E       tk, pid = common_exchange__scatter(tc, [(t["recv"][:, :, :], t["send"][:, :, :])], body=before_mix)
E     File "src/common/exchange.py:6, in common_exchange__scatter
E       made = body()
E     File "src/schedule.py:34, in before_mix
E       tk = pe_front__section(tc, a, t, k, ins, stream)
E     File "src/pe/front.py:105, in pe_front__section
E       dve(pe_front__DVE)
E     File "src/pe/front.py:84, in dve
E       pe_qkv__combine(nc, a, t, s, pe_front__TURNS, m)
E     File "src/pe/qkv.py:71, in pe_qkv__combine
E       s.t1.up(nc.vector.tensor_tensor(out=tmp, in0=a.bank(pe_qkv__TURN_BANK[m], n), in1=t["sinT"][:, cols], op=pe_qkv__ALU.mult))
E   Current Instruction Traceback:
E     File "test_sim_stack_pe_gru_lumina.py", line 1161, in test_tile_stack_pe_gru_lumina
E       _rtest()
E     File "test_sim_stack_pe_gru_lumina.py", line 867, in test_tile_stack_pe_gru_lumina
E       _ret = tile_stack_pe_gru_lumina_kernel(tc, ins, outs)
E     File "src/main.py:8, in tile_stack_pe_gru_lumina_kernel
E       schedule__run(tc, ins, outs)
E     File "src/schedule.py:40, in schedule__run
E       tk, pid = common_exchange__scatter(tc, [(t["recv"][:, :, :], t["send"][:, :, :])], body=before_mix)
E     File "src/common/exchange.py:6, in common_exchange__scatter
E       made = body()
E     File "src/schedule.py:34, in before_mix
E       tk = pe_front__section(tc, a, t, k, ins, stream)
E     File "src/pe/front.py:101, in pe_front__section
E       pe(pe_front__PE)
...
E       pe_qkv__values(nc, a, t, s, pe_front__TURNS, i)
E     File "src/pe/qkv.py:114, in pe_qkv__values
E       nc.tensor.matmul(ps, lhsT=t["hT"][:, ch, 128 * (2 * v + i) : 128 * (2 * v + i) + 128], rhs=t["wqkv"][:, 2, ch, :], start=ch == 0, stop=False)
E   (The other workers' errors are in this exception's `raised`, and on stderr.)
1 failed
~~~

## Why

In the changed kernel the rotation of k2 (m=4) and the matmuls of V3 both use PSUM bank 7. In src/pe/qkv.py, values for v == 3 waits on t1 for k2's count, so combine on DVE has read the bank before V3 writes it. With just that wait removed, the check failed: worker 1's PsumBankConflict named this DVE read and the PE write of values, with PE synchronized only through DVE instruction #90, not #91. That run isolates this wait; the runs isolate neither the other new waits nor what orders bc_e before src/pe/ln_m.py line 84. The source before the change passed with k2's rotation in bank 5 and V3 in bank 7; with both in bank 7, the version that waited for k2's read passed and the one without this wait failed.

Read before the verdict: src/pe/plan.py:1-80, src/pe/qkv.py:1-80, src/pe/qkv.py:80-140, src/pe/front.py:1-80, src/pe/attention.py:1-80, src/pe/ln_a.py:1-80, src/pe/load.py:1-60, src/pe/front.py:80-115, src/common/sems.py:1-45, src/common/turns.py:1-15, src/pe/ln_m.py:55-88.
